# Will this change to a Trainium2 kernel pass its check?

The kernel runs 3 model parts in a row (ditl, mixerb, mamba370) on the 8 cores of one Trainium2 chip. It is written with Tile and Bass and kept as a source tree under src/, which a build step joins into one file. The check builds it, runs it in the instruction-level simulator with the race detector on, and compares the outputs with a reference. The source before the change passes.

## The change

~~~diff
--- a/src/common/memory_map.py
+++ b/src/common/memory_map.py
@@ -22,11 +22,12 @@
 _put("pick", [128, 2, 32], BF16, "boot", "end")
 _put("rows", [1, 1152], BF16, "boot", "end")
 _put("vec_a", [36, 128], BF16, "boot", "mod")
-_put("vec_b", [76, 128], BF16, "boot", "attn")
+_put("vec_b", [74, 128], BF16, "boot", "attn")
 _put("col_a", [128, 36], F32, "boot", "end")
-_put("col_b", [128, 76], F32, "boot", "end")
+_put("col_b", [128, 74], F32, "boot", "end")
 _put("power", [128, 1], F32, "boot", "end")
-_put("heads", [128, 8], BF16, "boot", "end")
+_put("heads", [128, 12], BF16, "boot", "end")
+_put("skip", [128, 4], F32, "boot", "end")
 _put("cond", [128, 8], BF16, "mod", "mod")
 _put("mod_mine", [128, 6], F32, "mod", "mod")
 _put("mod", [128, 6, 8], F32, "norm1", "end")
--- a/src/mamba370/config.py
+++ b/src/mamba370/config.py
@@ -5,7 +5,8 @@
 HEADS = 4
 OWN = 32
 GET, PUT, VAL = 0, 1, 2
-G_A, TAP_PG, TAP_VAL, G_O, SKIP = 48, 56, 64, 72, 74
+G_A, TAP_PG, TAP_VAL, G_O = 48, 56, 64, 72
+DT_BIAS, A_LOG, SKIP = 0, 4, 8
 MS_BANK, TOK_BANK, DT_BANK = 0, 1, 2
 U_BANKS = (3, 4, 5, 6)
 GATE_BANK = 7
--- a/src/mamba370/decay.py
+++ b/src/mamba370/decay.py
@@ -1,14 +1,14 @@
 from concourse import mybir
-from src.mamba370.config import DECAY_BANKS, DT_BANK, HEADS, RUN_BANK
+from src.mamba370.config import A_LOG, DECAY_BANKS, DT_BANK, DT_BIAS, HEADS, RUN_BANK
 ALU, ACTF = mybir.AluOpType, mybir.ActivationFunctionType
 def dt(prog, sec, ready):
     nc, sb, act, dve = prog.nc, prog.sb, prog.act, prog.dve
     pre, low, dts, a, parts, rate = (sb(n) for n in ("dt_pre", "dt_low", "dt", "a", "a_parts", "rate"))
     src, heads, tok = prog.banks.f32(DT_BANK), sb("heads"), sb("tok")
-    rated = act.up(nc.scalar.activation(rate[:], heads[:, 4:8], ACTF.Exp))
+    rated = act.up(nc.scalar.activation(rate[:], heads[:, A_LOG : A_LOG + HEADS], ACTF.Exp))
     dve.after(*ready)
     for j in range(2):
-        m = dve.up(nc.vector.scalar_tensor_tensor(pre[:, j, :], src[:, j * HEADS : (j + 1) * HEADS], tok[:, j : j + 1], heads[:, 0:4], ALU.mult, ALU.add))
+        m = dve.up(nc.vector.scalar_tensor_tensor(pre[:, j, :], src[:, j * HEADS : (j + 1) * HEADS], tok[:, j : j + 1], heads[:, DT_BIAS : DT_BIAS + HEADS], ALU.mult, ALU.add))
     read = m
     dve.after(m)
     m = dve.up(nc.vector.tensor_scalar(low[:], pre[:], -1.0, None, ALU.mult))
--- a/src/mamba370/loads.py
+++ b/src/mamba370/loads.py
@@ -1,6 +1,6 @@
 import concourse.bass as bass
 from src.common.loading import tiles_of, vector_rows
-from src.mamba370.config import G_A, G_O, SKIP, TAP_PG, TAP_VAL
+from src.mamba370.config import G_A, G_O, TAP_PG, TAP_VAL
 def vectors(prog, vec):
     ins = prog.ins
     out = vector_rows(vec, [(ins["mamba370_g_a"], G_A, 8), (ins["mamba370_g_o"], G_O, 2)])
@@ -9,14 +9,11 @@
         out.append((vec[TAP_PG + 4 * i : TAP_PG + 4 * i + 4, :], taps[:, first : first + 128]))
     for i in range(2):
         out.append((vec[TAP_VAL + 4 * i : TAP_VAL + 4 * i + 4, :], taps[:, bass.ds(prog.pid * 256 + i * 128, 128)]))
-    for i in range(2):
-        skip = ins["mamba370_skip"][2 * i : 2 * i + 2].unsqueeze(1).to_broadcast([2, 64]).unsqueeze(0)
-        out.append((vec[SKIP + i : SKIP + i + 1, :].rearrange("p (h e) -> p h e", h=2), skip))
     return out
 def all_of(prog):
     sb, ins = prog.sb, prog.ins
     w_u = ins["mamba370_w_u"]
-    heads = [(sb("heads")[:, 4 * i : 4 * i + 4], ins["mamba370_" + n][:].partition_broadcast(128)) for i, n in enumerate(("dt_bias", "a_log"))]
+    heads = [(sb("heads")[:, 4 * i : 4 * i + 4], ins["mamba370_" + n][:].partition_broadcast(128)) for i, n in enumerate(("dt_bias", "a_log", "skip"))]
     out = [(sb("heads"), heads), (sb("w_dt"), [(sb("w_dt")[:], tiles_of(ins["mamba370_w_dt"][:, :]))])]
     out.append((sb("w_pg"), [(sb("w_pg")[:], tiles_of(w_u[:, 2048:2304]))]))
     out.append((sb("w_val"), [(sb("w_val")[:], tiles_of(w_u[:, bass.ds(prog.pid * 256, 256)]))]))
--- a/src/mamba370/setup.py
+++ b/src/mamba370/setup.py
@@ -3,15 +3,17 @@
 ALU = mybir.AluOpType
 def diagonals(prog):
     nc, sb, pool = prog.nc, prog.sb, prog.pool
-    diag, col, ub = sb("diag"), sb("col_b"), sb("ub")
+    diag, col, ub, skip = sb("diag"), sb("col_b"), sb("ub"), sb("skip")
     with prog.section("mamba_setup") as sec:
         for tile in range(4):
             first = (TAP_PG if tile < 2 else TAP_VAL) + 4 * (tile % 2)
             for tap in range(4):
                 c = first + tap
                 nc.gpsimd.tensor_scalar(diag[:, 4 * tile + tap, :], sb("ident")[:], col[:, c : c + 1], None, ALU.mult)
-        for i in range(2):
-            nc.gpsimd.tensor_scalar(diag[:, 16 + i, :], sb("ident")[:], col[:, SKIP + i : SKIP + i + 1], None, ALU.mult)
+        pool.after(pool.up(nc.gpsimd.tensor_copy(skip[:], sb("heads")[:, SKIP : SKIP + 4])))
+        for h in range(4):
+            rows = slice(64 * (h % 2), 64 * (h % 2) + 64)
+            pool.after(pool.up(nc.gpsimd.tensor_scalar(diag[rows, 16 + h // 2, :], sb("ident")[rows, :], skip[rows, h : h + 1], None, ALU.mult)))
         m = pool.up(nc.gpsimd.memset(ub[:, :, 0:3], 0.0))
-        sec.free(m, diag, col, ub, sb("ident"))
+        sec.free(m, diag, col, ub, skip, sb("heads"), sb("ident"))
 
~~~

## Review

The change moves the skip vector from rows 74 and 75 of vec_b (columns of col_b) into heads and a new tile skip. Which lines over src name heads, skip, col_b, vec_b, diag or the SKIP constant?

~~~text
$ grep -rnE '"heads"|skip|SKIP|col_b|vec_b|"diag"|mamba_setup|diagonals|\b7[46]\b' src
src/mixerb/sums.py:8:    x1, parts, bias = sb("x1m"), sb(f"partm_all{block}"), sb("col_b")[:, B_DN[block] : B_DN[block] + FT]
src/mixerb/sums.py:14:                                 start=ft == j == 0, stop=False, skip_group_check=True)
src/mixerb/sums.py:19:        sec.free(m, out, prog.banks.pair(SUM_BANK // 2), sb("col_b"))
src/mixerb/channel_norm.py:8:    x1, xc, hc, st, col = sb("x1m"), sb("xc"), sb("hc"), sb("stat3"), sb("col_b")
src/mixerb/channel_mix.py:6:    bias = sb("col_b")[:, B_UP[block] : B_UP[block] + 3]
src/mixerb/channel_mix.py:11:        sec.hold(prog.act, sb("col_b"))
src/mixerb/token_mix.py:19:                                                       bias=sb("col_b")[:, b : b + 1]))
src/mixerb/token_mix.py:21:        sec.hold(act, sb("col_b"))
src/schedule.py:10:from src.mamba370 import setup as mamba_setup
src/schedule.py:44:        mamba_setup.diagonals(prog)
src/schedule.py:48:    vec = prog.sb("vec_b")
src/common/partials.py:4:        inst = nc.tensor.matmul(out, prog.sb("ident")[:], parts[:, s], start=s == 0 and not begun, stop=s == 7, skip_group_check=begun)
src/common/memory_map.py:25:_put("vec_b", [76, 128], BF16, "boot", "attn")
src/common/memory_map.py:27:_put("col_b", [128, 76], F32, "boot", "end")
src/common/memory_map.py:29:_put("heads", [128, 8], BF16, "boot", "end")
src/common/memory_map.py:76:_put("diag", [128, 18, 128], BF16, "boot", "mixing")
src/mamba370/mixing.py:31:def skips(prog, *ready):
src/mamba370/mixing.py:35:        nc.tensor.matmul(prog.banks.f32(MIX_BANKS[i])[:, 0:T], sb("diag")[:, 16 + i, :], sb("uc")[:, VAL + i, :], start=True, stop=True)
src/mamba370/mixing.py:42:        nc.tensor.matmul(out[rows, 0:T], vdt[:, 0, h * 64 : (h + 1) * 64], lf[:, h, 0:T], start=False, stop=False, skip_group_check=True)
src/mamba370/mixing.py:43:        inst = nc.tensor.matmul(out[rows, 128:T], vdt[:, 1, h * 64 : (h + 1) * 64], lf[:, h, T:384], start=False, stop=True, skip_group_check=True)
src/mamba370/norm.py:15:        gained = dve.up(nc.vector.tensor_scalar(dst, src, sb("col_b")[:, G_A + ft : G_A + ft + 1], None, ALU.mult))
src/mamba370/config.py:8:G_A, TAP_PG, TAP_VAL, G_O, SKIP = 48, 56, 64, 72, 74
src/mamba370/layer.py:30:        mixing.skips(prog, silu[VAL + 1])
src/mamba370/layer.py:35:            g, s = mixing.gate(prog, i, sb("col_b")[:, G_O + i : G_O + i + 1], m, m_sg)
src/mamba370/layer.py:40:                                "fade", "link", "lf", "vdt", "m2", "m2g", "sqm", "diag", "col_b", "power", "ident", "mean")]
src/mamba370/decay.py:7:    src, heads, tok = prog.banks.f32(DT_BANK), sb("heads"), sb("tok")
src/mamba370/setup.py:2:from src.mamba370.config import SKIP, TAP_PG, TAP_VAL
src/mamba370/setup.py:4:def diagonals(prog):
src/mamba370/setup.py:6:    diag, col, ub = sb("diag"), sb("col_b"), sb("ub")
src/mamba370/setup.py:7:    with prog.section("mamba_setup") as sec:
src/mamba370/setup.py:14:            nc.gpsimd.tensor_scalar(diag[:, 16 + i, :], sb("ident")[:], col[:, SKIP + i : SKIP + i + 1], None, ALU.mult)
src/mamba370/conv.py:9:        inst = nc.tensor.matmul(out, sb("diag")[:, 4 * tile + tap, :], sb("ub")[:, tile, tap : tap + T], start=tap == 0, stop=tap == 3)
src/mamba370/loads.py:3:from src.mamba370.config import G_A, G_O, SKIP, TAP_PG, TAP_VAL
src/mamba370/loads.py:13:        skip = ins["mamba370_skip"][2 * i : 2 * i + 2].unsqueeze(1).to_broadcast([2, 64]).unsqueeze(0)
src/mamba370/loads.py:14:        out.append((vec[SKIP + i : SKIP + i + 1, :].rearrange("p (h e) -> p h e", h=2), skip))
src/mamba370/loads.py:19:    heads = [(sb("heads")[:, 4 * i : 4 * i + 4], ins["mamba370_" + n][:].partition_broadcast(128)) for i, n in enumerate(("dt_bias", "a_log"))]
src/mamba370/loads.py:20:    out = [(sb("heads"), heads), (sb("w_dt"), [(sb("w_dt")[:], tiles_of(ins["mamba370_w_dt"][:, :]))])]
src/mamba370/loads.py:29:    out |= {"mamba370_" + n: (cores,) for n in ("dt_bias", "a_log", "skip", "g_o")}
~~~

In the grep, setup.py line 14 reads SKIP columns of col_b, mixing.py line 35 reads diag 16 + i, and memory_map.py lines 25 to 29 size the tiles. Hazards to open: SBUF placement and total after resizing, the wait of Pool on the loads of heads, the release of heads against decay.py, col_b or vec_b readers of row 74 or 75, partition rules for row slices, head order. How does memory_map.py place tiles?

~~~text
$ cat -n src/common/memory_map.py | sed -n '1,80p'
1	from concourse import mybir
2	from src.common.phases import PHASE
3	F32, BF16 = mybir.dt.float32, mybir.dt.bfloat16
4	SLAB = 212_000
5	BUFFERS = {}
6	_at = {"next": 0}
7	def _put(name, shape, dtype, born, dies, at=None):
8	    size = 4 if dtype == F32 else 2
9	    for d in shape[1:]:
10	        size *= d
11	    off = _at["next"] if at is None else at
12	    BUFFERS[name] = (off, shape, dtype, PHASE[born], PHASE[dies])
13	    _at["next"] = off + size + -size % 32
14	    return _at["next"]
15	_put("table", [128, 896], F32, "boot", "boot", at=0)
16	_put("ident", [128, 128], BF16, "boot", "end")
17	_put("steps", [128, 384], BF16, "boot", "end")
18	_put("mask3", [128, 384], BF16, "boot", "end")
19	_put("mean", [128, 128], BF16, "boot", "end")
20	_put("ones", [128, 128], BF16, "boot", "end")
21	_put("pick32", [128, 2, 32], F32, "boot", "boot")
22	_put("pick", [128, 2, 32], BF16, "boot", "end")
23	_put("rows", [1, 1152], BF16, "boot", "end")
24	_put("vec_a", [36, 128], BF16, "boot", "mod")
25	_put("vec_b", [76, 128], BF16, "boot", "attn")
26	_put("col_a", [128, 36], F32, "boot", "end")
27	_put("col_b", [128, 76], F32, "boot", "end")
28	_put("power", [128, 1], F32, "boot", "end")
29	_put("heads", [128, 8], BF16, "boot", "end")
30	_put("cond", [128, 8], BF16, "mod", "mod")
31	_put("mod_mine", [128, 6], F32, "mod", "mod")
32	_put("mod", [128, 6, 8], F32, "norm1", "end")
33	_put("stat1", [128, 4, 16], F32, "norm1", "norm1")
34	_put("gated", [128, 2, 8], F32, "norm1", "end")
35	_put("stat2", [128, 64], F32, "attn", "attn")
36	_w = _put("w_mod", [128, 8, 768], BF16, "boot", "mod", at=10_240)
37	_put("w_q", [128, 8, 128], BF16, "boot", "qkv")
38	_put("w_k", [128, 8, 128], BF16, "boot", "qkv")
39	_put("w_v", [128, 8, 128], BF16, "boot", "qkv")
40	_put("w_o", [128, 8, 1024], BF16, "boot", "proj")
41	_put("w_up", [128, 8, 512], BF16, "boot", "ffn")
42	_put("w_dn", [128, 4, 1024], BF16, "boot", "ffn")
43	for _i in range(2):
44	    _put(f"tu{_i}", [128, 2, 384], BF16, "boot", "sum1")
45	    _put(f"td{_i}", [128, 3, 256], BF16, "boot", "sum1")
46	    _put(f"cu{_i}", [128, 6, 384], BF16, "boot", "sum1")
47	    _put(f"cd{_i}", [128, 3, 768], BF16, "boot", "sum1")
48	    _put(f"g_t{_i}", [128, 768], BF16, "boot", "sum1")
49	    _put(f"b_t{_i}", [128, 768], BF16, "boot", "sum1")
50	for _n, _c in (("w_pg", 256), ("w_val", 256), ("w_z", 256), ("w_dt", 4)):
51	    _put(_n, [128, 8, _c], BF16, "boot", "min")
52	_put("w_om", [128, 2, 1024], BF16, "boot", "mout")
53	_x = _put("x", [128, 4, 1024], BF16, "boot", "norm1", at=108_608)
54	_put("xh", [128, 4, 1024], BF16, "norm1", "norm1")
55	_put("hT", [128, 8, 512], BF16, "norm1", "qkv")
56	_put("qT", [128, 512], BF16, "qkv", "attn")
57	_put("kT", [128, 512], BF16, "qkv", "attn")
58	_put("val", [128, 4, 128], BF16, "qkv", "attn")
59	for _i in range(4):
60	    _put(f"prob{_i}", [128, 512], BF16, "attn", "attn")
61	for _i in range(4):
62	    _put(f"probT{_i}", [128, 4, 128], BF16, "attn", "attn")
63	for _i in range(2):
64	    _put(f"mix{_i}", [128, 128], BF16, "attn", "attn")
65	_put("xo", [64, 1024], BF16, "boot", "norm1")
66	_put("xoT", [128, 8, 64], F32, "norm1", "proj")
67	for _h in "ba":
68	    _put("mixT_" + _h, [128, 8, 32], BF16, "attn", "proj")
69	    _put("x1_" + _h, [128, 8, 32], F32, "proj", "fin")
70	    _put("x1h_" + _h, [128, 8, 32], BF16, "proj", "proj")
71	    _put("cen_" + _h, [128, 8, 32], F32, "proj", "proj")
72	    _put("sq_" + _h, [128, 8, 32], BF16, "proj", "proj")
73	    _put("rstd_" + _h, [128, 32], F32, "proj", "proj")
74	    _put("h2_" + _h, [128, 8, 32], BF16, "proj", "ffn")
75	    _put("y0_" + _h, [128, 8, 32], BF16, "fin", "fin")
76	_put("diag", [128, 18, 128], BF16, "boot", "mixing")
77	_put("ub", [128, 4, 260], BF16, "boot", "min")
78	for _h in "ba":
79	    _put("hid_" + _h, [128, 4, 256], BF16, "ffn", "ffn", at=_x - 8192 if _h == "b" else None)
80	    _put("part_" + _h, [128, 8, 8, 32], BF16, "ffn", "fin")
~~~

What does schedule.py do with vec_b and col_b near lines 44 to 48, and in which order do the loads and mamba_setup come?

~~~text
$ cat -n src/schedule.py | sed -n '1,80p'
1	from src.common import consts
2	from src.common.program import Program
3	from src.common.loading import vector_rows
4	from src.ditl import loads as ditl_loads
5	from src.ditl import attention, ffn, finish, mod, norm1, output, own, proj, qkv
6	from src.mamba370 import layer as mamba_layer
7	from src.mamba370 import loads as mamba_loads
8	from src.mamba370 import out as mamba_out
9	from src.mamba370 import output as mamba_output
10	from src.mamba370 import setup as mamba_setup
11	from src.mixerb import channel_mix, channel_norm, sums, token_mix, token_norm
12	from src.mixerb import loads as mixerb_loads
13	from src.mixerb import output as mixerb_output
14	def run(tc, ins, outs):
15	    prog = Program(tc, ins, outs)
16	    with tc.manual_schedule(), prog.exchange.open() as handle:
17	        prog.exchange.attach(handle)
18	        table, eye = consts.tables(tc.nc)
19	        prog.stream.run("loads_first", ditl_loads.first(prog, table, eye, mixerb_loads.rows(prog)))
20	        prog.stream.run("loads_second", ditl_loads.second(prog))
21	        later(prog)
22	        consts.build(prog)
23	        consts.columns(prog, "a", 7)
24	        mod.project(prog)
25	        prog.exchange.gather("mod_all", prog.sb("mod_mine"))
26	        norm1.normalize(prog)
27	        mod.spread(prog)
28	        own.turn(prog)
29	        own.biases(prog)
30	        qkv.project(prog)
31	        attention.attend(prog)
32	        for half in "ba":
33	            prog.exchange.scatter("mix_all_" + half, prog.sb("mixT_" + half))
34	        for half in "ba":
35	            proj.project(prog, half)
36	            prog.exchange.gather("h2_all_" + half, prog.sb("h2_" + half))
37	        for half in "ba":
38	            ffn.run(prog, half)
39	            prog.exchange.scatter("part_all_" + half, prog.sb("part_" + half))
40	        for half in "ba":
41	            finish.finish(prog, half)
42	            prog.exchange.gather("y0_all_" + half, prog.sb("y0_" + half))
43	        consts.columns(prog, "b", 7)
44	        mamba_setup.diagonals(prog)
45	        mixer(prog)
46	        mamba(prog)
47	def later(prog):
48	    vec = prog.sb("vec_b")
49	    loads = [(vec, vector_rows(vec, mixerb_loads.vectors(prog.ins)) + mamba_loads.vectors(prog, vec))]
50	    for i in range(2):
51	        loads += mixerb_loads.block(prog, i)
52	    loads += mamba_loads.all_of(prog)
53	    prog.stream.run("loads_later", loads)
54	def mixer(prog):
55	    sb, exchange = prog.sb, prog.exchange
56	    for i, (every, rows, tiles) in enumerate((("y0_all_b", "y0_rows_b", 8), ("x2_all", "x2_rows", 6))):
57	        token_norm.normalize(prog, i, sb(every), sb(rows), tiles)
58	        if i == 0:
59	            output.rows_out(prog, prog.outs[0], 256, sb(rows))
60	        token_mix.mix(prog, i, sb(rows))
61	        channel_norm.normalize(prog, i)
62	        channel_mix.run(prog, i)
63	        exchange.scatter(f"partm_all{i}", sb(f"partm{i}"))
64	        if i == 0:
65	            output.store(prog, "a")
66	        out = sb("x2" if i == 0 else "y1")
67	        sums.add(prog, i, out)
68	        exchange.gather("x2_all" if i == 0 else "y1_all", out)
69	    mixerb_output.store(prog)
70	def mamba(prog):
71	    mamba_layer.run(prog)
72	    prog.exchange.scatter("partu_all", prog.sb("partu"))
73	    mamba_out.finish(prog)
74	    prog.exchange.gather("y2_all", prog.sb("y2"))
75	    mamba_output.store(prog)
~~~

Placement is sequential with 32-byte rounding: from 3584 the sizes reach col_b at 9248, power 9568, heads 9600, then skip 9632 to 9664; cond, mod_mine, mod, stat1, gated and stat2 move up 32 bytes, gated ends at 10240 where w_mod starts, stat2 spans 10240 to 10496. schedule.py puts mamba_setup at line 44, after columns. Who else lies near 10240 during attn?

~~~text
$ cat -n src/common/memory_map.py | sed -n '80,159p'
80	    _put("part_" + _h, [128, 8, 8, 32], BF16, "ffn", "fin")
81	_put("y0_rows_b", [128, 2, 1024], BF16, "fin", "tok1", at=BUFFERS["hT"][0])
82	_put("y0_rows_a", [128, 2, 1024], BF16, "fin", "tok1")
83	_put("xn", [128, 2, 768], BF16, "tok0", "tok1", at=BUFFERS["w_mod"][0])
84	_put("ht", [128, 2, 768], BF16, "tok0", "tok1")
85	_put("u", [128, 3, 768], BF16, "tok0", "tok1")
86	_put("x1m", [128, 2, 768], BF16, "tok0", "sum1")
87	_put("xc", [128, 2, 768], BF16, "chan0", "chan1")
88	_put("hidm", [128, 3, 256], BF16, "chan0", "chan1")
89	_put("hc", [128, 6, 256], BF16, "chan0", "chan1", at=BUFFERS["prob0"][0])
90	_put("x2_rows", [128, 2, 768], BF16, "tok1", "tok1")
91	for _i in range(2):
92	    _put(f"partm{_i}", [128, 8, 6, 32], BF16, f"chan{_i}", f"sum{_i}", at=BUFFERS["x1_b"][0] if _i == 0 else None)
93	_put("x2", [128, 6, 32], BF16, "sum0", "sum0")
94	_put("y1", [128, 6, 32], BF16, "sum1", "end")
95	_put("y1_rows", [128, 2, 768], BF16, "min", "end", at=BUFFERS["prob0"][0])
96	_put("stat3", [128, 2, 16], F32, "tok0", "chan1", at=BUFFERS["stat1"][0])
97	_put("xg", [128, 8, 256], BF16, "min", "min", at=BUFFERS["w_o"][0])
98	_put("sqy", [128, 6, 256], BF16, "min", "min")
99	_put("rst", [128, 256], F32, "min", "min")
100	_put("tok", [128, 2], F32, "min", "min")
101	_put("gu", [128, 2, 256], F32, "min", "min")
102	_put("uc", [128, 4, 256], BF16, "min", "mixing")
103	_put("sg", [128, 2, 256], BF16, "min", "mixing")
104	for _n in ("dt_pre", "dt_low", "dt", "a", "neg_run"):
105	    _put(_n, [128, 2, 4], F32, "min", "mixing")
106	_put("a_parts", [128, 2, 2, 4], BF16, "min", "mixing")
107	_put("rate", [128, 4], F32, "min", "mixing")
108	_put("fade", [128, 4, 384], BF16, "min", "mixing")
109	_put("link", [128, 384], BF16, "min", "mixing")
110	_put("lf", [128, 4, 384], BF16, "mixing", "mixing")
111	_put("vdt", [128, 2, 256], BF16, "mixing", "mixing")
112	for _n in ("m2", "m2g", "sqm"):
113	    _put(_n, [128, 2, 256], BF16, "mixing", "mout")
114	_put("partu", [128, 8, 9, 32], BF16, "mout", "msum")
115	_put("rst2", [128, 32], F32, "msum", "msum")
116	_put("tmp2", [128, 8, 32], F32, "msum", "msum")
117	_put("y2", [128, 8, 32], BF16, "msum", "end")
118	_put("y2_rows", [128, 2, 1024], BF16, "end", "end", at=BUFFERS["xg"][0])
119	_put("mod_all", [128, 8, 6], F32, "boot", "end", at=165_216)
120	for _h in "ba":
121	    _put("mix_all_" + _h, [128, 8, 32], BF16, "boot", "end")
122	    _put("h2_all_" + _h, [128, 8, 8, 32], BF16, "boot", "end")
123	    _put("part_all_" + _h, [128, 8, 8, 32], BF16, "boot", "end")
124	    _put("y0_all_" + _h, [128, 8, 8, 32], BF16, "boot", "end")
125	for _i in range(2):
126	    _put(f"partm_all{_i}", [128, 8, 6, 32], BF16, "boot", "end")
127	_put("x2_all", [128, 8, 6, 32], BF16, "boot", "end")
128	_put("y1_all", [128, 8, 6, 32], BF16, "boot", "end")
129	_put("partu_all", [128, 8, 9, 32], BF16, "boot", "end")
130	_put("y2_all", [128, 8, 8, 32], BF16, "boot", "end")
~~~

Schedule.py lines 48 to 53 stream vec_b and heads in loads_later, line 43 builds columns b from 7. Which functions define sections, hold, free, up, after and the stream, and in which files?

~~~text
$ grep -rnE '^ *(def|class) |PHASE|BUFFERS' src/common
src/common/partials.py:1:def add_up(prog, out, parts, begun=False):
src/common/arena.py:2:from src.common.memory_map import BUFFERS, SLAB
src/common/arena.py:4:def _bytes(shape, dtype):
src/common/arena.py:9:def check_plan():
src/common/arena.py:10:    spans = [(off, off + _bytes(shape, dtype), born, dies, name) for name, (off, shape, dtype, born, dies) in BUFFERS.items()]
src/common/arena.py:16:class Arena:
src/common/arena.py:17:    def __init__(self, nc):
src/common/arena.py:24:            for name, (off, shape, dtype, _, _) in BUFFERS.items()
src/common/arena.py:26:    def __getitem__(self, name):
src/common/banks.py:4:class Banks:
src/common/banks.py:5:    def __init__(self, nc):
src/common/banks.py:7:    def pair(self, i):
src/common/banks.py:9:    def f32(self, bank):
src/common/banks.py:11:    def b16(self, bank):
src/common/banks.py:13:    def wide(self, i, cols):
src/common/stream.py:2:class Stream:
src/common/stream.py:3:    def __init__(self, prog):
src/common/stream.py:8:    def run(self, name, loads):
src/common/lanes.py:3:class Lane:
src/common/lanes.py:4:    def __init__(self, tc, name, engine):
src/common/lanes.py:7:    def up(self, inst):
src/common/lanes.py:11:    def after(self, *marks):
src/common/lanes.py:15:class Section:
src/common/lanes.py:16:    def __init__(self, prog, name):
src/common/lanes.py:18:    def __enter__(self):
src/common/lanes.py:24:    def free(self, mark, *tensors):
src/common/lanes.py:26:    def hold(self, lane, *tensors):
src/common/lanes.py:28:    def loaded(self, sem, count, *tensors):
src/common/lanes.py:30:    def __exit__(self, kind, value, trace):
src/common/lanes.py:38:def make_lanes(tc):
src/common/mlp.py:4:def up_gelu(prog, sec, w, tiles, hid, bias, banks, ready=None):
src/common/mlp.py:20:def down_parts(prog, sec, w, hid, part, made, banks, whole=None):
src/common/memory_map.py:2:from src.common.phases import PHASE
src/common/memory_map.py:5:BUFFERS = {}
src/common/memory_map.py:7:def _put(name, shape, dtype, born, dies, at=None):
src/common/memory_map.py:12:    BUFFERS[name] = (off, shape, dtype, PHASE[born], PHASE[dies])
src/common/memory_map.py:81:_put("y0_rows_b", [128, 2, 1024], BF16, "fin", "tok1", at=BUFFERS["hT"][0])
src/common/memory_map.py:83:_put("xn", [128, 2, 768], BF16, "tok0", "tok1", at=BUFFERS["w_mod"][0])
src/common/memory_map.py:89:_put("hc", [128, 6, 256], BF16, "chan0", "chan1", at=BUFFERS["prob0"][0])
src/common/memory_map.py:92:    _put(f"partm{_i}", [128, 8, 6, 32], BF16, f"chan{_i}", f"sum{_i}", at=BUFFERS["x1_b"][0] if _i == 0 else None)
(74 lines in all)
~~~

The at= placements of memory_map.py under 10240 are table, from 0 to 3584 in phase boot, and stat3 on stat1 (9920) in later phases; stat2 lies on the start of w_mod, which dies at mod, and xn is born at tok0. So placement leaves skip at 9632 alone. How do Lane and Section turn up, after and free into waits, and does after wait on its own engine?

~~~text
$ cat -n src/common/lanes.py | sed -n '1,60p'
1	from concourse import mybir
2	ENGINES = ("pe", "act", "dve", "pool")
3	class Lane:
4	    def __init__(self, tc, name, engine):
5	        self.name, self.eng, self.n = name, engine, 0
6	        self.sem = tc.alloc_semaphore("lane_" + name)
7	    def up(self, inst):
8	        inst.then_inc(self.sem, 1)
9	        self.n += 1
10	        return (self, self.n)
11	    def after(self, *marks):
12	        for m in marks:
13	            if m is not None:
14	                self.eng.wait_ge(m[0].sem, m[1])
15	class Section:
16	    def __init__(self, prog, name):
17	        self.prog, self.name, self.done, self.held = prog, name, {}, []
18	    def __enter__(self):
19	        for lane in self.prog.lanes:
20	            lane.n = 0
21	        self.guard = self.prog.tc.tile_critical(name=self.name, done=self.done)
22	        self.guard.__enter__()
23	        return self
24	    def free(self, mark, *tensors):
25	        self.done.setdefault((mark[0].sem, mark[1]), []).extend(t[:] for t in tensors)
26	    def hold(self, lane, *tensors):
27	        self.held.append((lane, tensors))
28	    def loaded(self, sem, count, *tensors):
29	        self.done.setdefault((sem, count), []).extend(t[:] for t in tensors)
30	    def __exit__(self, kind, value, trace):
31	        if kind is None:
32	            for lane, tensors in self.held:
33	                self.free((lane, lane.n), *tensors)
34	            for lane in self.prog.lanes:
35	                if lane.n:
36	                    self.done.setdefault((lane.sem, lane.n), [])
37	        return self.guard.__exit__(kind, value, trace)
38	def make_lanes(tc):
39	    nc = tc.nc
40	    return [Lane(tc, n, e) for n, e in zip(ENGINES, (nc.tensor, nc.scalar, nc.vector, nc.gpsimd))]
~~~

The listing named src/common/stream.py as holder of the load stream. How does Stream.run count the DMA arrivals?

~~~text
$ cat -n src/common/stream.py | sed -n '1,60p'
1	RING = 12
2	class Stream:
3	    def __init__(self, prog):
4	        self.prog = prog
5	        self.sems = [prog.tc.alloc_semaphore(f"stream{i}") for i in range(RING)]
6	        self.issued = 0
7	        self.landed = [0] * RING
8	    def run(self, name, loads):
9	        nc, done = self.prog.nc, {}
10	        start = list(self.landed)
11	        with self.prog.tc.tile_critical(name=name, done=done):
12	            for tensor, pieces in loads:
13	                i = self.issued % RING
14	                if self.landed[i] > start[i]:
15	                    nc.sync.wait_ge(self.sems[i], self.landed[i] - start[i])
16	                for dst, src in pieces:
17	                    nc.sync.dma_start(dst, src).then_inc(self.sems[i], 16)
18	                    self.landed[i] += 16
19	                done.setdefault((self.sems[i], self.landed[i] - start[i]), []).append(tensor[:])
20	                self.issued += 1
~~~

Who transposes vec_b into col_b is not yet shown. Which lines of consts.py hold the row counts?

~~~text
$ grep -rnE . src/common/consts.py
1:import numpy as np
2:from concourse import mybir
3:NEVER = -1e30
4:def tables(nc):
5:    s, t, one = np.arange(128)[:, None], np.arange(128)[None, :], np.ones((128, 128))
6:    mask = np.where(s <= t, 0.0, NEVER)
7:    table = np.concatenate([s == t, s <= t, one, one, mask, 0 * one, mask], axis=1).astype(np.float32)
8:    return nc.inline_tensor(table, name="const_table"), nc.inline_tensor(np.eye(256, dtype=np.float32), name="const_eye")
9:def build(prog):
10:    nc, sb = prog.nc, prog.sb
11:    dve, pool = prog.dve, prog.pool
12:    with prog.section("consts") as sec:
13:        table = sb("table")
14:        m = dve.up(nc.vector.tensor_copy(sb("ident")[:], table[:, 0:128]))
15:        sec.free(m, sb("ident"))
16:        m = pool.up(nc.gpsimd.memset(sb("rows")[0:1, 640:1152], 1.0))
17:        sec.free(m, sb("rows"))
18:        m = pool.up(nc.gpsimd.memset(sb("power")[:], -0.5))
19:        sec.free(m, sb("power"))
20:        m = pool.up(nc.gpsimd.memset(sb("mean")[:], 1.0 / 1024))
21:        sec.free(m, sb("mean"))
22:        m = pool.up(nc.gpsimd.memset(sb("ones")[:], 1.0))
23:        sec.free(m, sb("ones"))
24:        dve.up(nc.vector.tensor_copy(sb("steps")[:], table[:, 128:512]))
25:        m = dve.up(nc.vector.tensor_copy(sb("mask3")[:], table[:, 512:896]))
26:        sec.free(m, sb("steps"), sb("mask3"), table)
27:        m = dve.up(nc.vector.tensor_copy(sb("pick")[:], sb("pick32")[:]))
28:        sec.free(m, sb("pick"), sb("pick32"))
29:def columns(prog, name, bank):
30:    nc, pe, act = prog.nc, prog.pe, prog.act
31:    vec, col = prog.sb("vec_" + name), prog.sb("col_" + name)
32:    n, pair = vec.shape[0], prog.banks.pair(bank // 2)
33:    out = prog.banks.b16(bank)[:, 0:n]
34:    with prog.section("columns_" + name) as sec:
35:        m = pe.up(nc.tensor.transpose(out, vec[:], prog.sb("ident")[0:n, 0:n]))
36:        sec.free(m, vec, prog.sb("ident"))
37:        act.after(m)
38:        m = act.up(nc.scalar.activation(col[:], out, mybir.ActivationFunctionType.Copy))
39:        sec.free(m, col, pair)
~~~

Lane.after waits even on its own engine; Stream.run books a tensor at the count after its last piece, and three heads pieces add 48 to the count of their semaphore; columns_b takes row count and identity size from vec.shape[0]. Rows 72 and 73 are then the last ones. Does the core split in loads.py give skip four heads?

~~~text
$ cat -n src/mamba370/loads.py | sed -n '1,40p'
1	import concourse.bass as bass
2	from src.common.loading import tiles_of, vector_rows
3	from src.mamba370.config import G_A, G_O, SKIP, TAP_PG, TAP_VAL
4	def vectors(prog, vec):
5	    ins = prog.ins
6	    out = vector_rows(vec, [(ins["mamba370_g_a"], G_A, 8), (ins["mamba370_g_o"], G_O, 2)])
7	    taps = ins["mamba370_taps"]
8	    for i, first in enumerate((2176, 2048)):
9	        out.append((vec[TAP_PG + 4 * i : TAP_PG + 4 * i + 4, :], taps[:, first : first + 128]))
10	    for i in range(2):
11	        out.append((vec[TAP_VAL + 4 * i : TAP_VAL + 4 * i + 4, :], taps[:, bass.ds(prog.pid * 256 + i * 128, 128)]))
12	    for i in range(2):
13	        skip = ins["mamba370_skip"][2 * i : 2 * i + 2].unsqueeze(1).to_broadcast([2, 64]).unsqueeze(0)
14	        out.append((vec[SKIP + i : SKIP + i + 1, :].rearrange("p (h e) -> p h e", h=2), skip))
15	    return out
16	def all_of(prog):
17	    sb, ins = prog.sb, prog.ins
18	    w_u = ins["mamba370_w_u"]
19	    heads = [(sb("heads")[:, 4 * i : 4 * i + 4], ins["mamba370_" + n][:].partition_broadcast(128)) for i, n in enumerate(("dt_bias", "a_log"))]
20	    out = [(sb("heads"), heads), (sb("w_dt"), [(sb("w_dt")[:], tiles_of(ins["mamba370_w_dt"][:, :]))])]
21	    out.append((sb("w_pg"), [(sb("w_pg")[:], tiles_of(w_u[:, 2048:2304]))]))
22	    out.append((sb("w_val"), [(sb("w_val")[:], tiles_of(w_u[:, bass.ds(prog.pid * 256, 256)]))]))
23	    for name, key in (("w_z", "w_z"), ("w_om", "w_o")):
24	        out.append((sb(name), [(sb(name)[:], tiles_of(ins["mamba370_" + key][:, :]))]))
25	    return out
26	def spec():
27	    cores = ("core_a", "core_b", "hbm")
28	    out = {"mamba370_" + n: (None, cores) for n in ("w_z", "w_dt")}
29	    out |= {"mamba370_" + n: (cores,) for n in ("dt_bias", "a_log", "skip", "g_o")}
30	    return out | {"mamba370_w_o": (cores, None)}
~~~

The tiles heads and diag are read in the Mamba layer. Does layer.py open one section with its frees, and is heads among the tensors that it frees or holds near line 40?

~~~text
$ cat -n src/mamba370/layer.py | sed -n '1,50p'
1	from src.mamba370 import conv, decay, mixing, norm, out, proj
2	from src.mamba370.config import GET, G_O, HEADS, PUT, VAL
3	def run(prog):
4	    sb = prog.sb
5	    act, dve = prog.act, prog.dve
6	    with prog.section("mamba") as sec:
7	        gained, squared = norm.gains(prog, sec)
8	        m_dt = proj.dt(prog, sec, gained)
9	        u = {GET: proj.u_tile(prog, sec, GET)}
10	        m_rst, m_tok, rst_read = norm.roots(prog, sec, squared)
11	        for tile in (PUT, VAL, VAL + 1):
12	            u[tile] = proj.u_tile(prog, sec, tile)
13	        gates = proj.gates(prog, sec)
14	        m_dt, m_parts, dt_read = decay.dt(prog, sec, (m_dt, m_tok))
15	        ub = {tile: proj.scale_u(prog, tile, (u[tile], m_rst)) for tile in (GET, PUT, VAL, VAL + 1)}
16	        m_neg = decay.runs(prog, sec, m_parts, ub[VAL + 1])
17	        gu = proj.scale_gates(prog, (gates,))
18	        spread = [decay.spread(prog, sec, 0, dt_read), decay.spread(prog, sec, 1, ub[GET])]
19	        conved = {GET: conv.convolve(prog, GET, (ub[GET], rst_read)), PUT: conv.convolve(prog, PUT, (ub[PUT], m_tok))}
20	        fades = [decay.fade(prog, h, spread[h], m_neg) for h in (0, 1)]
21	        conved[VAL] = conv.convolve(prog, VAL, (ub[VAL], ub[PUT]))
22	        conved[VAL + 1] = conv.convolve(prog, VAL + 1, (ub[VAL + 1],))
23	        for h in (2, 3):
24	            spread.append(decay.spread(prog, sec, h, fades[h - 2]))
25	            fades.append(decay.fade(prog, h, spread[h]))
26	        silu = {tile: conv.silu(prog, tile, conved[tile]) for tile in (GET, PUT, VAL, VAL + 1)}
27	        linked = mixing.link(prog, sec, silu[GET], silu[PUT], m_neg)
28	        m_vdt = mixing.values(prog, sec, m_dt, silu[VAL], silu[VAL + 1])
29	        m_sg = conv.silu_gates(prog, gu)
30	        mixing.skips(prog, silu[VAL + 1])
31	        lf = [mixing.weights(prog, h, fades[h], linked) for h in range(HEADS)]
32	        gated, squares = [], []
33	        for i in range(2):
34	            m = mixing.heads(prog, i, lf[2 * i + 1], m_vdt)
35	            g, s = mixing.gate(prog, i, sb("col_b")[:, G_O + i : G_O + i + 1], m, m_sg)
36	            gated.append(g)
37	            squares.append(s)
38	        out.parts(prog, sec, gated, squares)
39	        work = [sb(n) for n in ("xg", "sqy", "rst", "tok", "ub", "gu", "uc", "sg", "dt_pre", "dt_low", "dt", "a", "a_parts", "rate", "neg_run",
40	                                "fade", "link", "lf", "vdt", "m2", "m2g", "sqm", "diag", "col_b", "power", "ident", "mean")]
41	        for lane in prog.lanes:
42	            sec.hold(lane, *work)
43	        for lane in (act, dve):
44	            sec.hold(lane, *prog.banks.pairs)
~~~

Section.free only fills the dictionary handed to tile_critical, so the library decides which waits it gives. Where in the docs is tile_critical described?

~~~text
$ grep -rnE 'tile_critical|manual_schedule' docs
(library or docs, not printed)
~~~

With the diff, the two 4-wide writes into heads in loads.py become three, into 12 columns, and skip is split like dt_bias (line 29); layer.py lines 39 and 40 do not list heads among work. The grep in docs pointed to 02-tile.md lines 118 to 176. When does Pool wait for the heads load in mamba_setup, and what does listing tiles under a count promise?

~~~text
$ cat -n docs/trainium-docs/programming-models/02-tile.md | sed -n '116,182p'
(library or docs, not printed)
~~~

According to 02-tile.md, in a section with done= Tile still orders each body instruction behind what was done before on the tensors that this instruction accesses, and a tile listed under one key counts as finished at that key's value. That orders the Pool copy behind the load of heads. Not read: arena.py, decay.py and mixerb/loads.py. Does the run confirm that the changed kernel passes?

## Verdict

1. Change: skip goes by DMA into heads columns 8 to 11; Pool copies it to the F32 tile skip and scales ident by half tiles of partitions.
2. Memory: col_b [128, 74] still rounds to 320 bytes, vec_b to 256, heads to 32. skip lies at 9632; later small tiles move 32 bytes, gated ends at 10240, the start of w_mod. stat2 (attn) shares bytes with w_mod (dead after mod) and xn (born tok0), as before. Closed by memory_map.py.
3. Load: stream.py line 19 lists heads after its last piece. Tile makes the Pool copy wait for it. Loads go out early on sync, with ring waits on earlier loads.
4. Tile adds no waits between the instructions of the body. The copy is followed by pool.after(pool.up(...)), so the scalar reads of skip are ordered. The lane counts reach 6, and sec.free lists diag, skip and heads at that last mark. PE reads of diag in section mamba wait for it.
5. Columns: vec_b rows 72 and 73 are the last of the Mamba vectors; consts.py line 32 takes the row count from the shape. The SKIP grep showed no other reader of 74 or 75.
6. Values: head h fills partitions 64(h%2) onward of diag 16 + h//2, matching the old row layout, with the same BF16 rounding.
7. Most weight: step 4, closed. Open: arena.py and other frees of heads, unread, weighed small.

Forecast: passes.

## The check

~~~text
tile_stack_ditl_mixerb_mamba370.py: 51 modules, 1441 lines
Relative error of output 0 in the simulator: 2.311e-03
Relative error of output 1 in the simulator: 5.333e-03
Relative error of output 2 in the simulator: 6.825e-03
1 passed
~~~

## What the pass rests on

The changed kernel passed, with relative errors from 2.311e-03 to 6.825e-03. The verdict gave most weight to the wait after the copy into skip. The patch drops that wait alone and keeps the increment, so the lane counts stay. Does the race detector object to the scalar read of skip by the first half-tile tensor_scalar?

In section mamba_setup the body is raw, so Tile adds no wait between its Pool instructions. pool.after on the tensor_copy makes Pool wait until its copy of skip has been counted before tensor_scalar takes skip[rows, 0:1] as its scalar operand. Without that wait the scalar can likely be fetched while the copy is still in the Pool pipeline. The race detector should report a write and a read of skip at 9632, both on Pool, that nothing orders: a data race.

~~~diff
--- a/src/mamba370/setup.py
+++ b/src/mamba370/setup.py
@@ -10,7 +10,7 @@
             for tap in range(4):
                 c = first + tap
                 nc.gpsimd.tensor_scalar(diag[:, 4 * tile + tap, :], sb("ident")[:], col[:, c : c + 1], None, ALU.mult)
-        pool.after(pool.up(nc.gpsimd.tensor_copy(skip[:], sb("heads")[:, SKIP : SKIP + 4])))
+        pool.up(nc.gpsimd.tensor_copy(skip[:], sb("heads")[:, SKIP : SKIP + 4]))
         for h in range(4):
             rows = slice(64 * (h % 2), 64 * (h % 2) + 64)
             pool.after(pool.up(nc.gpsimd.tensor_scalar(diag[rows, 16 + h // 2, :], sb("ident")[rows, :], skip[rows, h : h + 1], None, ALU.mult)))
~~~

Data race: the simulator's race detector should raise RaceCondition on the tile skip between the Pool tensor_copy and the first Pool tensor_scalar that reads it as scalar. The build should go through.

~~~text
tile_stack_ditl_mixerb_mamba370.py: 51 modules, 1441 lines
E   concourse.bass_interp.WorkerRaceCondition: Worker process crashed during simulation: 1 (exit code 1), 2 (exit code 1), 3 (exit code 1), 4 (exit code 1), 5 (exit code 1), 6 (exit code 1), 7 (exit code 1)
E   Worker 1 raised bass_rust.RaceCondition: Single-core race (core 0)
E   READ(timed_kernel/skip_111) without proper synchronization with prior op WRITE(timed_kernel/skip_111) which is Pool instruction #43, but this READ is only synchronized with Pool instructions through #26.
E   Prior Instruction I-1324 :  PL TensorCopy wait:S[lane_pool]>=20 out=[dt.float32@timed_kernel/skip_111_set:[[4, 128], [1, 4]]] in=[dt.bfloat16@timed_kernel/heads_110_set+8:[[12, 128], [1, 4]]]  update:S[lane_pool]++1 layer=timed_kernel
E   Current Instruction I-1325 :  PL TensorScalarPtr out=[dt.bfloat16@timed_kernel/diag_176_set+2048:[[2304, 64], [1, 128]]] in=[dt.bfloat16@timed_kernel/ident_97_set:[[128, 64], [1, 128]], dt.float32@timed_kernel/skip_111_set:[[4, 64], [1, 1]]] op0=AluOpType.mult reverse0=False op1=AluOpType.bypass reverse1=False apply_transpose=False is_tensor_scalar_addr=False is_scalar_tensor_tensor=False is_tensor_tensor_scan=False negate_second_output=False  update:S[lane_pool]++1 layer=timed_kernel
E   Prior WRITE AP: PhysicalAccessPattern(ap=[[4, 128], [1, 4]], offset=0, dtype=dt.float32, dynamic_ap_info=None, memref='timed_kernel/skip_111', memsetref='timed_kernel/skip_111_set', shape_register=None, bass_ap=None)
E   Current READ AP: PhysicalAccessPattern(ap=[[4, 64], [1, 1]], offset=0, dtype=dt.float32, dynamic_ap_info=None, memref='timed_kernel/skip_111', memsetref='timed_kernel/skip_111_set', shape_register=None, bass_ap=None)
E   Shadow view of prior WRITE:1008
E   Shadow view of current READ:1011
E   Prior Instruction Traceback:
E     File "test_sim_stack_ditl_mixerb_mamba370.py", line 1161, in test_tile_stack_ditl_mixerb_mamba370
E       _rtest()
E     File "test_sim_stack_ditl_mixerb_mamba370.py", line 867, in test_tile_stack_ditl_mixerb_mamba370
E       _ret = tile_stack_ditl_mixerb_mamba370_kernel(tc, ins, outs)
E     File "src/main.py:8, in tile_stack_ditl_mixerb_mamba370_kernel
E       schedule__run(tc, ins, outs)
E     File "src/schedule.py:44, in schedule__run
E       mamba370_setup__diagonals(prog)
E     File "src/mamba370/setup.py:13, in mamba370_setup__diagonals
E       pool.up(nc.gpsimd.tensor_copy(skip[:], sb("heads")[:, mamba370_config__SKIP : mamba370_config__SKIP + 4]))
E   Current Instruction Traceback:
E     File "test_sim_stack_ditl_mixerb_mamba370.py", line 1161, in test_tile_stack_ditl_mixerb_mamba370
E       _rtest()
E     File "test_sim_stack_ditl_mixerb_mamba370.py", line 867, in test_tile_stack_ditl_mixerb_mamba370
E       _ret = tile_stack_ditl_mixerb_mamba370_kernel(tc, ins, outs)
E     File "src/main.py:8, in tile_stack_ditl_mixerb_mamba370_kernel
E       schedule__run(tc, ins, outs)
E     File "src/schedule.py:44, in schedule__run
E       mamba370_setup__diagonals(prog)
E     File "src/mamba370/setup.py:16, in mamba370_setup__diagonals
E       pool.after(pool.up(nc.gpsimd.tensor_scalar(diag[rows, 16 + h // 2, :], sb("ident")[rows, :], skip[rows, h : h + 1], None, mamba370_setup__ALU.mult)))
E   caused by RuntimeError: in instruction I-1325: OpDebugInfo(OpDebugInfoData { op_name: None, tensorizer_id: None, filename: Some("tile_stack_ditl_mixerb_mamba370.py"), lineno: Some(1170), bass_funcname: Some("mamba370_setup__diagonals"), kernel_name: Some("test_tile_stack_ditl_mixerb_mamba370:timed_kernel"), 
E   (The other workers' errors are in this exception's `raised`, and on stderr.)
1 failed
~~~

## Why

In src/mamba370/setup.py, section mamba_setup now writes the tile skip with a Pool tensor_copy from heads, and Pool tensor_scalar instructions read skip as their scalar operand. The copy increments lane_pool, and pool.after makes Pool wait for that count before the first read. The changed kernel passed. With that one wait removed and the increment kept, the check failed with RaceCondition: the read by I-1325 was synchronized with Pool only through #26, while the copy was #43. The runs do not isolate the placement, the load of heads or the waits after each tensor_scalar.

In these runs, scalars that Pool wrote in mamba_setup held with a lane_pool wait before their first read and raced without it, while the source before the change, whose scalars came from section columns_b, passed without pool.after there.

Read before the verdict: src/common/memory_map.py:1-80, src/schedule.py:1-80, src/common/memory_map.py:80-159, src/common/lanes.py:1-60, src/common/stream.py:1-60, src/mamba370/loads.py:1-40, src/mamba370/layer.py:1-50, docs/trainium-docs/programming-models/02-tile.md:116-182.
